# Will this change to a Trainium2 kernel pass its check?

The kernel runs 3 model parts in a row (mamba780, stable3, mt5d) on the 8 cores of one Trainium2 chip. It is written with Tile and Bass and kept as a source tree under src/, which a build step joins into one file. The check builds it, runs it in the instruction-level simulator with the race detector on, and compares the outputs with a reference. The source before the change passes.

## The change

~~~diff
--- a/src/mt5d/forward.py
+++ b/src/mt5d/forward.py
@@ -2,6 +2,7 @@
 from src.common.pipeline import accumulate, evacuate
 from src.mt5d import config as c
 Act, Alu = mybir.ActivationFunctionType, mybir.AluOpType
+GELU = Act.Gelu_apprx_tanh
 def hidden(g, p, at):
     nc, pe, act, dve = g.nc, g.pe, g.act, g.dve
     nc.tensor.wait_ge(dve.sem, at.xt)
@@ -21,7 +22,7 @@
         scaled = dve.up(nc.vector.tensor_tensor(out[:], ps, p.rb[:].unsqueeze(1).to_broadcast([128, c.HT, c.T]), Alu.mult))
         if out is p.gate:
             nc.scalar.wait_ge(dve.sem, scaled)
-            gelu = act.up(nc.scalar.activation(p.act[:], p.gate[:], Act.Gelu_apprx_tanh))
+            gelu = act.up(nc.scalar.activation(p.act[:], p.gate[:], GELU))
     nc.vector.wait_ge(act.sem, gelu)
     nc.vector.wait_ge(dve.sem, scaled)
     at.hid = dve.up(nc.vector.tensor_tensor(p.hid[:], p.act[:], p.up[:], Alu.mult))
--- a/src/schedule.py
+++ b/src/schedule.py
@@ -132,7 +132,6 @@
         t_norm.norm(g, t, at, t.x, 0)
         nc.sync.wait_ge(g.pe.sem, g.pe.n)
         t_load.out_weights(g, ins, "w_o", t.wo)
-        s_load.rest_weights(g, s, ins, at.pid)
         own_attention.projections(g, t, at)
         own_attention.scores(g, t, at)
         src.values()
@@ -144,6 +143,7 @@
     with g.section("cross attention"):
         halves = add_out.add_out(g, t, at, t.every1, t.wo, t.x, t.x1)
         nc.sync.wait_ge(g.pe.sem, at.added)
+        rest = s_load.rest_weights(g, s, ins, at.pid)
         t_load.out_weights(g, ins, "w_co", t.wco)
         for name, tile in (("w_gate", t.wg), ("w_up", t.wu), ("w_down", t.wd)):
             t_load.rows(g, ins, name, tile)
@@ -152,6 +152,7 @@
         t_norm.spread(g, t, at)
         t_norm.queries(g, t, at, q, 3)
         cross_attention.scores(g, t, at)
+        nc.tensor.wait_ge(*rest[0])
         done = out.multiply(g, s, s.wo_rest, 2, mid)
         cross_attention.softmax(g, t, at)
         cross_attention.mix(g, t, at)
@@ -165,7 +166,7 @@
     with g.section("forward"):
         g.stream.vectors("t_own", nc.sync, [(t.x2_own, t.x2_own[:], t.x2[:, bass.ds(at.pid * 96, 96)])], t.x2)
         t_norm.norm(g, t, at, t.x2, 2)
-        switch(g, EXP_TANH)
+        nc.scalar.preload_act_table(forward.GELU)
         forward.hidden(g, t, at)
         t_norm.spread(g, t, at)
         forward.activate(g, t, at)
--- a/src/stable3/load.py
+++ b/src/stable3/load.py
@@ -25,8 +25,8 @@
     g.stream.load(p.wo_head, p.wo_head[:], rows[:, :, bass.ds(pid * c.HEAD_OUT, c.HEAD_OUT)])
 def rest_weights(g, p, ins, pid):
     rows = ins["stable3_w_o"].rearrange("(k p) c -> p k c", p=c.HEAD)
-    g.stream.load(p.wo_rest, p.wo_rest[:, :, :c.MID_OUT], rows[:, :, bass.ds(pid * c.MID_OUT + 768, c.MID_OUT)])
-    g.stream.load(p.wo_rest, p.wo_rest[:, :, c.MID_OUT:], rows[:, :, bass.ds(pid * c.TAIL_OUT + c.INNER, c.TAIL_OUT)])
+    return [g.stream.load(p.wo_rest, p.wo_rest[:, :, :c.MID_OUT], rows[:, :, bass.ds(pid * c.MID_OUT + 768, c.MID_OUT)]),
+            g.stream.load(p.wo_rest, p.wo_rest[:, :, c.MID_OUT:], rows[:, :, bass.ds(pid * c.TAIL_OUT + c.INNER, c.TAIL_OUT)])]
 def residual(g, p, y0, pid):
     flat = y0[32:].rearrange("p r c -> p (r c)")
     return g.stream.vectors("s_own", g.nc.gpsimd, [
~~~

## Review

The diff moves the call s_load.rest_weights in src/schedule.py to a later section, adds a wait on rest[0] before out.multiply, and replaces the switch to EXP_TANH. From those hunks: what precedes the moved load and the new wait in src/schedule.py?

~~~text
$ cat -n src/schedule.py | sed -n '112,190p'
112	        values.new_weights(g, s, at)
113	        values.values(g, s, at, v_loads, 2)
114	        values.finish(g, s, at)
115	    x.gather(s.every[:, :32 * sc.B].rearrange("p (r h b) -> p r h b", r=8, h=sc.HEADS), s.mix[:], "R p h b -> S p R h b")
116	    src = source.Source(g, t)
117	    with g.section("source"):
118	        prepare.prepare(g, t)
119	        src.turn("ADADAD")
120	    with g.section("head out"):
121	        span = slice(0, sc.HEAD_OUT)
122	        out.add(g, s.y_head, s.x_head, 2, span, out.multiply(g, s, s.wo_head, 2, span))
123	    x.gather(t.x[:], s.y_head[:], "R p c -> S p R c")
124	    with g.section("source keys"):
125	        src.keys(0)
126	        src.keys(1)
127	    return src
128	def decoder(g, s, t, at, x, ins, outs, src):
129	    nc = g.nc
130	    every1, every2 = (e[:].rearrange("p (r t) -> p r t", r=8) for e in (t.every1, t.every2))
131	    with g.section("own attention"):
132	        t_norm.norm(g, t, at, t.x, 0)
133	        nc.sync.wait_ge(g.pe.sem, g.pe.n)
134	        t_load.out_weights(g, ins, "w_o", t.wo)
135	        s_load.rest_weights(g, s, ins, at.pid)
136	        own_attention.projections(g, t, at)
137	        own_attention.scores(g, t, at)
138	        src.values()
139	        own_attention.mix(g, t, at)
140	    x.gather(every1, t.mix[:], "R p t -> S p R t")
141	    with g.section("clock a"):
142	        warm(g, 7, 13)
143	    mid, tail = slice(0, sc.MID_OUT), slice(sc.MID_OUT, sc.REST_OUT)
144	    with g.section("cross attention"):
145	        halves = add_out.add_out(g, t, at, t.every1, t.wo, t.x, t.x1)
146	        nc.sync.wait_ge(g.pe.sem, at.added)
147	        t_load.out_weights(g, ins, "w_co", t.wco)
148	        for name, tile in (("w_gate", t.wg), ("w_up", t.wu), ("w_down", t.wd)):
149	            t_load.rows(g, ins, name, tile)
150	        t_norm.norm(g, t, at, t.x1, 1, halves)
151	        q = t_norm.project(g, t, at, t.wcq, 3)
152	        t_norm.spread(g, t, at)
153	        t_norm.queries(g, t, at, q, 3)
154	        cross_attention.scores(g, t, at)
155	        done = out.multiply(g, s, s.wo_rest, 2, mid)
156	        cross_attention.softmax(g, t, at)
157	        cross_attention.mix(g, t, at)
158	        out.add(g, s.y_rest, s.x_rest, 2, mid, done)
159	    x.gather(every2, t.cmix[:], "R p t -> S p R t")
160	    with g.section("cross out"):
161	        done = out.multiply(g, s, s.wo_rest, 7, tail)
162	        halves = add_out.add_out(g, t, at, t.every2, t.wco, t.x1, t.x2)
163	        out.add(g, s.y_rest, s.x_rest, 7, tail, done)
164	    x.gather(t.rests[:], s.y_rest[:], "R p c -> S p R c")
165	    with g.section("forward"):
166	        g.stream.vectors("t_own", nc.sync, [(t.x2_own, t.x2_own[:], t.x2[:, bass.ds(at.pid * 96, 96)])], t.x2)
167	        t_norm.norm(g, t, at, t.x2, 2)
168	        switch(g, EXP_TANH)
169	        forward.hidden(g, t, at)
170	        t_norm.spread(g, t, at)
171	        forward.activate(g, t, at)
172	        forward.parts(g, t, at)
173	    x.deal(t.every3[:], t.parts[:], "R p S c -> S p R c")
174	    nc.sync.dma_start(out=by_core(outs[1][:, :768]), in_=t.x[:])
175	    nc.sync.dma_start(out=by_core(outs[1][:, 768:1536]), in_=t.rests[:, :, :sc.MID_OUT])
176	    nc.sync.dma_start(out=by_core(outs[1][:, 1536:]), in_=t.rests[:, :, sc.MID_OUT:])
177	    with g.section("last"):
178	        forward.finish(g, t)
179	    x.gather(t.last[:], t.y[:], "R p c -> S p R c")
180	    nc.sync.dma_start(out=by_core(outs[2][:, :]), in_=t.last[:])
181	def run(g, m, s, t, x, ins, outs):
182	    at = SimpleNamespace(pb={}, st={}, diag={}, powers={}, qb={})
183	    m.g_o = g.vectors.add(ins["mamba780_g_o"])
184	    t.gains = [g.vectors.add(ins["mt5d_" + name]) for name in ("g_a", "g_c", "g_m")]
185	    turns = keys.Keys(g, s)
186	    mamba(g, m, s, t, at, x, ins, outs, turns)
187	    src = stable(g, m, s, t, at, x, ins, outs, turns)
188	    decoder(g, s, t, at, x, ins, outs, src)
~~~

The moved load follows the sync wait for at.added at src/schedule.py:146; two out.multiply calls, lines 155 and 161, use s.wo_rest, and the diff waits for rest[0] before the first alone. From g.stream.load in the diff: what does src/common/stream.py return, and do its two transfers share a semaphore or queue?

~~~text
$ cat -n src/common/stream.py | sed -n '1,75p'
1	DEPTH = 8
2	class Stream:
3	    def __init__(self, tc):
4	        self.tc, self.nc = tc, tc.nc
5	        self.ring = [tc.alloc_semaphore(f"load{i}") for i in range(DEPTH)]
6	        self.counts, self.issued, self.done = [0] * DEPTH, 0, None
7	        self.flight = DEPTH
8	    def enter(self, done):
9	        self.counts, self.done = [0] * DEPTH, done
10	    def load(self, tensor, out, source):
11	        slot = self.issued % DEPTH
12	        sem = self.ring[slot]
13	        if self.counts[slot]:
14	            self.nc.sync.wait_ge(sem, self.counts[slot])
15	        before = (self.issued - self.flight) % DEPTH
16	        if self.flight < DEPTH and self.counts[before]:
17	            self.nc.sync.wait_ge(self.ring[before], self.counts[before])
18	        self.nc.sync.dma_start(out=out, in_=source).then_inc(sem, 16)
19	        self.issued += 1
20	        self.counts[slot] += 16
21	        self.done[(sem, self.counts[slot])] = [tensor[:]]
22	        return sem, self.counts[slot]
23	    def vectors(self, name, engine, loads, *sources):
24	        sem, count = self.tc.alloc_semaphore(name), 16 * len(loads)
25	        for _, out, source in loads:
26	            engine.dma_start(out=out, in_=source).then_inc(sem, 16)
27	        self.done[(sem, count)] = [t[:] for t in {id(t): t for t in [*sources, *(t for t, _, _ in loads)]}.values()]
28	        return sem, count
~~~

Lines 11 to 22 of src/common/stream.py answer that successive loads take successive ring semaphores and return the pair semaphore and count, and each registers its tensor in done. Following done, enter and flight from there: who consumes done, and where are the ring semaphores cleared or the counts reset?

~~~text
$ grep -rnE '\.done\b|done=|\.enter\(|flight|stream\.ring|sem_clear|\.clear\(|def section|def switch|preload_act_table|EXP_TANH|wo_rest' src
src/stable3/plan.py:13:        take(first, "wo_rest", [c.HEAD, 32, c.REST_OUT], BF16)
src/stable3/load.py:28:    g.stream.load(p.wo_rest, p.wo_rest[:, :, :c.MID_OUT], rows[:, :, bass.ds(pid * c.MID_OUT + 768, c.MID_OUT)])
src/stable3/load.py:29:    g.stream.load(p.wo_rest, p.wo_rest[:, :, c.MID_OUT:], rows[:, :, bass.ds(pid * c.TAIL_OUT + c.INNER, c.TAIL_OUT)])
src/schedule.py:6:from src.common.tables import EXP_TANH, LOG_EXP, switch
src/schedule.py:39:        at.cleared = links.clear(g, m)
src/schedule.py:40:        queries.clear(g, s)
src/schedule.py:47:        switch(g, EXP_TANH)
src/schedule.py:88:        values.clear(g, s, at)
src/schedule.py:155:        done = out.multiply(g, s, s.wo_rest, 2, mid)
src/schedule.py:161:        done = out.multiply(g, s, s.wo_rest, 7, tail)
src/schedule.py:168:        switch(g, EXP_TANH)
src/common/section.py:13:    def section(self, name):
src/common/section.py:18:                self.open.done.setdefault((count.sem, count.n), []).extend(t[:] for t in tensors)
src/common/section.py:21:        self.program, self.done = program, {}
src/common/section.py:22:        self.guard = program.tc.tile_critical(name=name, done=self.done)
src/common/section.py:28:        p.stream.enter(self.done)
src/common/stream.py:6:        self.counts, self.issued, self.done = [0] * DEPTH, 0, None
src/common/stream.py:7:        self.flight = DEPTH
src/common/stream.py:9:        self.counts, self.done = [0] * DEPTH, done
src/common/stream.py:15:        before = (self.issued - self.flight) % DEPTH
src/common/stream.py:16:        if self.flight < DEPTH and self.counts[before]:
src/common/stream.py:21:        self.done[(sem, self.counts[slot])] = [tensor[:]]
src/common/stream.py:27:        self.done[(sem, count)] = [t[:] for t in {id(t): t for t in [*sources, *(t for t, _, _ in loads)]}.values()]
src/common/tables.py:1:LOG_EXP, EXP_TANH = "natural_log_exp_and_others", "exp_and_others"
src/common/tables.py:2:def switch(g, name):
src/common/tables.py:3:    g.nc.scalar.preload_act_table_set(name)
~~~

The grep shows that src/common/section.py passes done to tile_critical at line 22 and enters the stream at line 28, which zeroes counts by line 9 of src/common/stream.py; it showed no ring clear. From these lines: how does a section register touched tensors, and what happens at its start and end?

~~~text
$ cat -n src/common/section.py | sed -n '1,60p'
1	class Count:
2	    def __init__(self, tc, name):
3	        self.sem, self.n = tc.alloc_semaphore(name), 0
4	    def up(self, instruction):
5	        instruction.then_inc(self.sem, 1)
6	        self.n += 1
7	        return self.n
8	class Program:
9	    def __init__(self, tc, arena, consts, vectors, stream):
10	        self.tc, self.nc, self.arena, self.consts, self.vectors, self.stream = tc, tc.nc, arena, consts, vectors, stream
11	        self.pe, self.act, self.dve, self.pool = (Count(tc, n) for n in ("pe", "act", "dve", "pool"))
12	        self.open = None
13	    def section(self, name):
14	        return Section(self, name)
15	    def finished(self, *tensors):
16	        for count in (self.pe, self.act, self.dve, self.pool):
17	            if count.n:
18	                self.open.done.setdefault((count.sem, count.n), []).extend(t[:] for t in tensors)
19	class Section:
20	    def __init__(self, program, name):
21	        self.program, self.done = program, {}
22	        self.guard = program.tc.tile_critical(name=name, done=self.done)
23	    def __enter__(self):
24	        p = self.program
25	        for count in (p.pe, p.act, p.dve, p.pool):
26	            count.n = 0
27	        p.open = self
28	        p.stream.enter(self.done)
29	        self.guard.__enter__()
30	        return self
31	    def __exit__(self, *error):
32	        self.program.open = None
33	        return self.guard.__exit__(*error)
~~~

The same grep shows out.multiply reading wo_rest at src/schedule.py:155 and 161, while the wait on rest[0] stands just ahead of the first. From that call: which k slices and columns does out.multiply read?

~~~text
$ cat -n src/stable3/out.py | sed -n '1,50p'
1	from concourse import mybir
2	from src.common.pipeline import accumulate
3	from src.stable3 import config as c
4	Alu = mybir.AluOpType
5	def multiply(g, p, weights, bank, cols):
6	    ps = g.arena.bank(bank)[:, :cols.stop - cols.start]
7	    done = accumulate(g, ps, ((p.every[:, c.B * i:c.B * i + 128], weights[:, i, cols]) for i in range(32)))
8	    g.finished(p.every, weights, g.arena.pairs[bank // 2])
9	    return done
10	def add(g, y, x, bank, cols, done):
11	    g.nc.vector.wait_ge(g.pe.sem, done)
12	    g.dve.up(g.nc.vector.tensor_tensor(y[:, cols], g.arena.bank(bank)[:c.B, :cols.stop - cols.start], x[:, cols], Alu.add))
13	    g.finished(y, x, g.arena.pairs[bank // 2])
~~~

The section lines show Python counts restarting at zero and done handed to tile_critical; src/stable3/out.py lines 5 to 9 show that multiply reads the 32 slices of the given columns, so the first call reads mid and rest[0] names the mid load. From src/stable3/plan.py:13 in the grep: where is wo_rest placed?

~~~text
$ cat -n src/stable3/plan.py | sed -n '1,60p'
1	from src.common.arena import BF16, F32
2	from src.stable3 import config as c
3	class Plan:
4	    def __init__(self, r):
5	        def take(region, name, shape, dtype):
6	            tensor = region.take("s_" + name, shape, dtype)
7	            setattr(self, name, tensor)
8	        keys, values, first, second, third = (x.again() for x in (r.keys, r.values, r.first, r.second, r.third))
9	        self.k = [keys.take(f"s_k{i}", [128, c.IN_TILE * c.ROW], BF16) for i in range(c.PAIRS // c.IN_TILE)]
10	        self.v = [values.take(f"s_v{i}", [128, c.IN_TILE * c.ROW], BF16) for i in range(c.PAIRS // c.IN_TILE)]
11	        self.w = [third.take(f"s_w{i}", [128, 3, c.GROUP, c.OWN], BF16) for i in range(c.KT // c.GROUP)]
12	        take(first, "wo_head", [c.HEAD, 32, c.HEAD_OUT], BF16)
13	        take(first, "wo_rest", [c.HEAD, 32, c.REST_OUT], BF16)
14	        take(r.values.again(49920), "h", [128, c.D], BF16)
15	        take(second, "every", [c.HEAD, 32 * c.B + 32], BF16)
16	        for name, shape, dtype in (
17	            ("gb", [128, 2, c.KT], BF16), ("gain", [128, 2, c.KT], F32), ("turn", [c.B, 2, 2 * c.ROT], BF16),
18	            ("sums", [128, 3], F32), ("weights", [128, 3], F32), ("mean", [128, 1], F32), ("sq", [128, 2], F32), ("var", [128, 1], F32), ("mean2", [128, 1], F32),
19	            ("log", [128, 1], F32), ("rstd", [128, 1], F32),
20	            ("ht", [128, c.KT, c.B], BF16), ("q", [c.B, c.HEADS, 2 * c.PAD + c.HEAD], BF16), ("k_new", [c.B, c.HEADS, c.HEAD], BF16), ("straight", [c.B, 2, c.HEADS, 2 * c.ROT], F32), ("swap", [c.B, 2, c.HEADS, 2, c.ROT], F32), ("k_raw", [c.B, c.HEADS, c.HEAD], F32),
21	            ("v_new", [c.B, c.OWN], BF16), ("s_new", [c.B, c.HEADS], F32),
22	            ("new", [128, c.THIRDS], F32), ("top", [128, c.THIRDS], F32), ("shift_by", [128, c.THIRDS], F32), ("total", [128, c.THIRDS], F32),
23	            ("p_new", [128, c.THIRDS], F32), ("inverse", [128, c.THIRDS], F32),
24	            ("by_seq", [c.B, 2, 16], F32),
25	            ("third", [c.B, c.THIRDS], F32),
26	            ("by_pair", [128, 16, 2], F32),
27	            ("by_head", [128, 2, 2], F32),
28	            ("by_side", [128, 2], F32),
29	            ("x_head", [c.B, c.HEAD_OUT], BF16), ("x_rest", [c.B, c.REST_OUT], BF16),
30	        ):
31	            take(r.rest, name, shape, dtype)
32	        work = r.third.again()
33	        for name, shape, dtype in (
34	            ("product", [c.B, c.HEADS, c.HEAD], F32), ("s_spread", [c.B, 2, 2, 16, 2], F32), ("qb", [128, 12, c.HEADS, c.B], BF16),
35	            ("mask", [128, c.LOW, 2, 16], F32), ("st", [128, c.THIRDS, c.SPAN], F32), ("e", [128, c.THIRDS, c.SPAN], BF16), ("p", [128, c.THIRDS, c.SPAN], BF16),
36	            ("pb", [128, c.THIRDS, c.LOW, c.IN_THIRD, 2 * c.HEADS], BF16), ("p_spread", [128, c.THIRDS, 32], F32),
37	            ("new_diag", [c.B, c.HEADS, c.B], BF16), ("mix", [c.HEAD, c.HEADS, c.B], BF16),
38	            ("y_head", [c.B, c.HEAD_OUT], BF16), ("y_rest", [c.B, c.REST_OUT], BF16),
39	        ):
40	            take(work, name, shape, dtype)
41	        self.spare = work
42	        self.gaps = [second, first, r.rest]
~~~

For the table change, src/common/tables.py:3 calls preload_act_table_set with a set name, whereas the diff calls preload_act_table with a function. From that name: where do the libraries define both?

~~~text
$ grep -rnE 'preload_act_table|gelu_apprx_tanh|def tile_critical' lib/concourse
(library or docs, not printed)
~~~

The plan shows wo_rest taken from region first after wo_head, at line 13, with first also listed in gaps at line 42; other users of that region are not shown. The library grep pointed to lib/concourse/tile_rust.pyi:849 for tile_critical. What does it promise for several done pairs on one tensor, such as the tail load and the multiply?

~~~text
$ cat -n lib/concourse/tile_rust.pyi | sed -n '845,915p'
(library or docs, not printed)
~~~

The same grep pointed to lib/concourse/bass_core_rust.pyi:485 for preload_act_table and line 488 for the set form. What does the function form accept?

~~~text
$ cat -n lib/concourse/bass_core_rust.pyi | sed -n '470,500p'
(library or docs, not printed)
~~~

The done pairs and the table choice are still open. The other open point is memory: the plan line 13 takes wo_rest from region first, and line 42 hands it on as a gap. Where else in src is region first taken?

~~~text
$ grep -rnE '\.first\b|gaps|Act\.[A-Z]|activation\(|nc\.scalar\.(copy|mul|act)|def (rows|out_weights|accumulate|evacuate)|class Region|wait_ge\(\*' src
src/main.py:28:        t = DecoderPlan(arena, s.spare, s.gaps)
src/stable3/norm.py:7:    nc.gpsimd.wait_ge(*ticket)
src/stable3/norm.py:18:        squares = act.up(nc.scalar.activation(p.h[:, span], x[:, span], Act.Square, accum_out=p.sq[:, i:i + 1]))
src/stable3/norm.py:45:                at.ht_act = act.up(nc.scalar.activation(p.ht[:, kt, :], src, Act.Identity, scale=gain, bias=bias))
src/stable3/queries.py:17:            nc.tensor.wait_ge(*free[bank])
src/stable3/values.py:30:            nc.tensor.wait_ge(*tickets[pair // c.IN_LOAD])
src/stable3/project.py:18:    at.k_raw = act.up(nc.scalar.copy(p.k_raw[:].rearrange("p h e -> p (h e)"), g.arena.bank(3)[:c.B, :c.OWN]))
src/stable3/project.py:19:    at.v_kept = act.up(nc.scalar.copy(p.v_new[:], g.arena.bank(4)[:c.B, :c.OWN]))
src/stable3/plan.py:8:        keys, values, first, second, third = (x.again() for x in (r.keys, r.values, r.first, r.second, r.third))
src/stable3/plan.py:42:        self.gaps = [second, first, r.rest]
src/stable3/scores.py:6:        nc.tensor.wait_ge(*ready)
src/stable3/scores.py:21:def rows(g, p, at, n, scored):
src/stable3/softmax.py:13:    at.new = act.up(nc.scalar.copy(p.new[:], ps))
src/stable3/keys.py:19:                nc.tensor.wait_ge(*self.free[side])
src/mamba780/mix.py:19:    at.m2 = act.up(nc.scalar.activation(p.m2[:], p.m[:], Act.Square))
src/mamba780/mix.py:23:    nc.tensor.wait_ge(*at.w_o)
src/mamba780/norm.py:10:    nc.tensor.wait_ge(*at.x)
src/mamba780/norm.py:18:            nc.vector.wait_ge(*at.early)
src/mamba780/norm.py:23:    nc.scalar.wait_ge(*at.x)
src/mamba780/norm.py:24:    squares = act.up(nc.scalar.activation(p.junk[:], p.x[:], Act.Square, accum_out=p.ssq[:]))
src/mamba780/decay.py:13:    size = act.up(nc.scalar.activation(p.z_abs[:], p.z[:], Act.Abs))
src/mamba780/decay.py:15:    power = act.up(nc.scalar.activation(p.z_exp[:], p.z_abs[:], Act.Exp, scale=-1.0))
src/mamba780/decay.py:17:    act.up(nc.scalar.activation(p.z_log[:], p.z_exp[:], Act.Ln, bias=1.0))
src/mamba780/decay.py:18:    ea = act.up(nc.scalar.activation(p.ea[:], p.a_log[:], Act.Exp))
src/mamba780/decay.py:34:        at.fade = act.up(nc.scalar.activation(p.fade[:, first:first + n, :].rearrange("p h t -> p (h t)"), ps, Act.Exp))
src/mamba780/gate.py:9:    nc.tensor.wait_ge(*at.w_z)
src/mamba780/gate.py:15:    tanh = act.up(nc.scalar.activation(p.gate_tanh[:], p.gate[:], Act.Tanh))
src/mamba780/plan.py:10:        first, second = r.first.again(), r.second.again()
src/mamba780/conv.py:10:    nc.tensor.wait_ge(*ticket)
src/mamba780/conv.py:24:                at.diag[m] = act.sem, act.up(nc.scalar.activation(out, k.ident[:], Act.Copy, scale=tap))
src/mamba780/conv.py:28:    nc.vector.wait_ge(*at.late)
src/mamba780/conv.py:38:    nc.tensor.wait_ge(*ready)
src/mamba780/conv.py:45:    nc.tensor.wait_ge(*at.diag[first + n - 1])
src/mamba780/conv.py:51:    tanh = act.up(nc.scalar.activation(p.tanh[:, span, :], ps, Act.Tanh))
src/schedule.py:82:        nc.sync.wait_ge(*own)
src/common/arena.py:5:class Region:
src/common/vectors.py:17:        nc.tensor.wait_ge(*ticket)
src/common/softmax.py:5:        last = g.act.up(g.nc.scalar.activation(out, source, Act.Exp, bias=shift, scale=scale, **({} if total is None else {"accum_out": total})))
src/common/pipeline.py:1:def accumulate(g, out, terms, start=True, stop=True):
src/common/pipeline.py:6:def evacuate(g, letter, out, ps, done):
(56 lines in all)
~~~

The stubs left the treatment of done pairs and the choice of table unshown; lines 485 to 487 accept a function. The capped grep also left region first open beyond src/main.py:28, src/stable3/plan.py:8 and src/mamba780/plan.py:10. What do the docs say of done pairs and the section boundary?

~~~text
$ grep -rnE 'done=|`done`|done dict|act_table|table set|table load|wait_critical_data_deps' docs
(library or docs, not printed)
~~~

From the plan that src/main.py:28 builds from s.gaps: which takes use those gaps, and which scalar operations run in mt5d?

~~~text
$ grep -rnE '(arena|mt5d/(load|plan)).*(again|take|self\.at|return|offset|Region|def )|mt5d/.*(nc\.scalar\.|stream\.|gaps)|take\(|again\(|stream\.load\(|nc\.scalar\.(activation|copy|mul)|at\.added =|gap' src/mt5d
src/mt5d/norm.py:13:    squares = act.up(nc.scalar.activation(p.junk[:], flat, Act.Square, accum_out=p.ssq[:]))
src/mt5d/add_out.py:17:            at.added = done
src/mt5d/own_attention.py:21:        at.v = act.up(nc.scalar.activation(p.v[:, i, cols], ps[:, cols], Act.Copy, scale=p.rstd[:]))
src/mt5d/plan.py:4:    def __init__(self, r, spare, gaps):
src/mt5d/plan.py:5:        def take(region, name, shape, dtype):
src/mt5d/plan.py:6:            setattr(self, name, region.take("t_" + name, shape, dtype))
src/mt5d/plan.py:7:        for region, names in zip(gaps, (("wq", "wk"), ("wv", "wck", "wcv"), ("wcq",))):
src/mt5d/plan.py:9:                take(region, name, [128, c.KT, c.OWN if name.endswith("v") else c.QK], BF16)
src/mt5d/plan.py:10:        keys, values = r.keys.again(), r.values.again()
src/mt5d/plan.py:17:            take(keys, name, shape, BF16)
src/mt5d/plan.py:24:            take(spare, name, shape, BF16)
src/mt5d/plan.py:36:            take(values, name, shape, dtype)
src/mt5d/forward.py:24:            gelu = act.up(nc.scalar.activation(p.act[:], p.gate[:], Act.Gelu_apprx_tanh))
src/mt5d/load.py:10:        tickets += [g.stream.load(tile, tile[:, :, :64], rows[:, :, bass.ds(a, 64)]),
src/mt5d/load.py:11:                    g.stream.load(tile, tile[:, :, 64:], rows[:, :, bass.ds(first, count)])]
src/mt5d/load.py:15:    return [g.stream.load(tile, tile[:, 0::2, :], blocks[:96]),
src/mt5d/load.py:16:            g.stream.load(tile, tile[:64, 1::2, :], blocks[128:]),
src/mt5d/load.py:17:            g.stream.load(tile, tile[64:, 1::2, :], blocks[96:128])]
src/mt5d/load.py:19:    return [g.stream.load(tile, tile[:], ins["mt5d_" + name].rearrange("(k p) c -> p k c", p=128))]
~~~

The docs grep answers the boundary question: where several done keys list one tile, the body has finished with it only once every one of those values is reached, and counts run from section entry. The mt5d grep showed the takes and three activation sites but not Region.again, nor which helper loads three parts. Does the changed kernel pass the check?

## Verdict

1. The change issues both wo_rest loads in "cross attention", after the sync wait at src/schedule.py:146, and preloads the table by GELU. 2. Before, the loads lay two sections earlier, in "own attention"; src/common/stream.py:21 registered them in done. 3. Mid read: rest[0] is the pair of the mid load (stream.py:22). PE waits for it before src/schedule.py:155, whose columns are mid. The tail load writes other columns. 4. Tail read: src/schedule.py:161 lies in the next section. Both loads list the whole tile in done, and by the docs the body has finished with such a tile only once the values of all its keys are reached. 5. Count: within a section, a ring semaphore is reused after the sync wait at stream.py:13-14, so a later load cannot replace the awaited 16. 6. Deadlock: sync waits for at.added, set in mt5d/add_out.py:17 by the call at src/schedule.py:145, ahead of the multiply on line 155. The rest loads precede the other loads of that section. 7. Memory: wo_rest keeps its place (stable3/plan.py:13) and is written later, with the same last reader. Region.again and the first-region neighbours were not read, so this is open, weighed as slight. 8. Table: the activation calls written in src/mt5d itself are Square, Copy and Gelu, and the preload names the Gelu function. The evacuate body and the choice of set were unread; likely harmless. 9. The weightiest risk, an unfinished tail load, is covered by done.

Forecast: passes.

## The check

~~~text
tile_stack_mamba780_stable3_mt5d.py: 46 modules, 1525 lines
Relative error of output 0 in the simulator: 3.768e-03
Relative error of output 1 in the simulator: 4.823e-03
Relative error of output 2 in the simulator: 7.770e-03
1 passed
~~~

## What the pass rests on

The check passed with relative errors 3.768e-03, 4.823e-03 and 7.770e-03, so the verdict holds, though a pass does not name the guard. The PE wait on rest[0] orders the mid load with its reader inside one section, where the docs say Tile adds no waits between the body's instructions. Does the check report a fault once that wait alone is gone?

In "cross attention" the mid part of s.wo_rest is now loaded by sync and read by out.multiply in the same section, where Tile adds no waits between instructions. nc.tensor.wait_ge(*rest[0]) makes PE wait for the 16 increments of the mid load. Without it nothing read so far orders that DMA write with the matrix reads, as the done entries serve accesses outside the section.

~~~diff
--- a/src/schedule.py
+++ b/src/schedule.py
@@ -152,7 +152,6 @@
         t_norm.spread(g, t, at)
         t_norm.queries(g, t, at, q, 3)
         cross_attention.scores(g, t, at)
-        nc.tensor.wait_ge(*rest[0])
         done = out.multiply(g, s, s.wo_rest, 2, mid)
         cross_attention.softmax(g, t, at)
         cross_attention.mix(g, t, at)
~~~

Data race: the race detector likely reports a RaceCondition on s_wo_rest, between the sync DMA load of the mid columns and the PE matrix reads of out.multiply in "cross attention".

~~~text
tile_stack_mamba780_stable3_mt5d.py: 46 modules, 1524 lines
E   concourse.bass_interp.WorkerRaceCondition: Worker process crashed during simulation: 1 (exit code 1), 2 (exit code 1), 3 (exit code 1), 4 (exit code 1), 5 (exit code 1), 6 (exit code 1), 7 (exit code 1), 8 (exit code 1)
E   Worker 1 raised bass_rust.RaceCondition: Single-core race (core 0)
E   READ(timed_kernel/s_wo_rest_173) without proper synchronization with prior op WRITE(timed_kernel/s_wo_rest_173) that updates load3 to 128, but this READ only waited on load3 >= 112. The prior op is SDMA packets on HWDGE queue of SP (qSPDynamicHW) engines 0,1,2,3,4,5,6,7,8,9,10,11,12,13,14,15 (#70 on engine 0).
E   Prior Instruction I-2594 :  SP DMACopy wait:S[load3]>=112 out=[dt.bfloat16@timed_kernel/s_wo_rest_173_set:[[7168, 80], [224, 32], [1, 96]], R64[SP_bcreg0_lo:SP_bcreg0_hi]] in=[dt.bfloat16@stable3_w_o_set:R[SP_tmp_3597][[2560, 80], [204800, 32], [1, 96]], R64[SP_bcreg0_lo:SP_bcreg0_hi]] queue=qSPDynamicHW mode=Copy oob_is_err=True cce_op=AluOpType.bypass single_packet=False ant_dge_precooked=True  update:S[load3]+=16 layer=timed_kernel
E   Current Instruction I-2643 :  PE Matmult out=[dt.float32@pair1_set:[[1024, 128], [1, 96]]] in=[dt.bfloat16@timed_kernel/s_wo_rest_173_set:[[7168, 80], [1, 96]], dt.bfloat16@timed_kernel/s_every_175_set:[[3104, 80], [1, 128]]] start_tensor_calc=True stop_tensor_calc=False tile_size=(128, 128) tile_position=(0, 0)  layer=timed_kernel
E   Prior WRITE AP: PhysicalAccessPattern(ap=[[7168, 80], [224, 32], [1, 96]], offset=0, dtype=dt.bfloat16, dynamic_ap_info=None, memref='timed_kernel/s_wo_rest_173', memsetref='timed_kernel/s_wo_rest_173_set', shape_register=None, bass_ap=None)
E   Current READ AP: PhysicalAccessPattern(ap=[[7168, 80], [1, 96]], offset=0, dtype=dt.bfloat16, dynamic_ap_info=None, memref='timed_kernel/s_wo_rest_173', memsetref='timed_kernel/s_wo_rest_173_set', shape_register=None, bass_ap=None)
E   Shadow view of prior WRITE:2708
E   Shadow view of current READ:2715
E   Prior Instruction Traceback:
E     File "test_sim_stack_mamba780_stable3_mt5d.py", line 1161, in test_tile_stack_mamba780_stable3_mt5d
E       _rtest()
E     File "test_sim_stack_mamba780_stable3_mt5d.py", line 867, in test_tile_stack_mamba780_stable3_mt5d
E       _ret = tile_stack_mamba780_stable3_mt5d_kernel(tc, ins, outs)
E     File "src/main.py:33, in tile_stack_mamba780_stable3_mt5d_kernel
E       schedule__run(g, m, s, t, common_exchange__Exchange(cc), ins, outs)
E     File "src/schedule.py:188, in schedule__run
E       schedule__decoder(g, s, t, at, x, ins, outs, src)
E     File "src/schedule.py:146, in schedule__decoder
E       rest = stable3_load__rest_weights(g, s, ins, at.pid)
E     File "src/stable3/load.py:28, in stable3_load__rest_weights
E       return [g.stream.load(p.wo_rest, p.wo_rest[:, :, :stable3_config__MID_OUT], rows[:, :, stable3_load__bass.ds(pid * stable3_config__MID_OUT + 768, stable3_config__MID_OUT)]),
E     File "src/common/stream.py:18, in load
E       self.nc.sync.dma_start(out=out, in_=source).then_inc(sem, 16)
E   Current Instruction Traceback:
E     File "test_sim_stack_mamba780_stable3_mt5d.py", line 1161, in test_tile_stack_mamba780_stable3_mt5d
E       _rtest()
E     File "test_sim_stack_mamba780_stable3_mt5d.py", line 867, in test_tile_stack_mamba780_stable3_mt5d
E       _ret = tile_stack_mamba780_stable3_mt5d_kernel(tc, ins, outs)
E     File "src/main.py:33, in tile_stack_mamba780_stable3_mt5d_kernel
E       schedule__run(g, m, s, t, common_exchange__Exchange(cc), ins, outs)
E     File "src/schedule.py:188, in schedule__run
E       schedule__decoder(g, s, t, at, x, ins, outs, src)
E     File "src/schedule.py:155, in schedule__decoder
E       done = stable3_out__multiply(g, s, s.wo_rest, 2, mid)
E     File "src/stable3/out.py:7, in stable3_out__multiply
E       done = common_pipeline__accumulate(g, ps, ((p.every[:, stable3_config__B * i:stable3_config__B * i + 128], weights[:, i, cols]) for i in range(32)))
E     File "src/common/pipeline.py:4, in common_pipeline__accumulate
E       last = g.nc.tensor.matmul(out, left, right, start=start and i == 0, stop=stop and i == len(terms) - 1)
E   caused by RuntimeError: in instruction I-2643: OpDebugInfo(OpDebugInfoData { op_name: None, tensorizer_id: None, filename: Some("tile_stack_mamba780_stable3_mt5d.py"), lineno: Some(291), bass_funcname: Some("common_pipeline__accumulate"), kernel_name: Some("test_tile_stack_mamba780_stable3_mt5d:timed_kernel"), 
E   (The other workers' errors are in this exception's `raised`, and on stderr.)
1 failed
~~~

## Why

In the changed src/schedule.py, sync loads the mid columns of s.wo_rest in "cross attention", and PE reads them there through out.multiply. The wait on rest[0], the pair that Stream.load in src/common/stream.py returned, holds PE until that load has arrived. With that wait alone removed, worker 1 raised a RaceCondition: the read had only waited on load3 >= 112, while the mid DMACopy updates load3 to 128. With the wait, the check passed. The tail columns are read in "cross out"; their load is listed in done, but no run isolates that order, nor the table preload by forward.GELU.

In these versions, the mid load issued in an earlier section than its PE read held without a wait on rest[0]; issued in the section of that read, it held with this wait and raced without it.

Read before the verdict: src/schedule.py:112-190, src/common/stream.py:1-75, src/common/section.py:1-60, src/stable3/out.py:1-50, src/stable3/plan.py:1-60, lib/concourse/tile_rust.pyi:845-915, lib/concourse/bass_core_rust.pyi:470-500.
